# Will this change to a Trainium2 kernel pass its check?

The kernel runs 3 model parts in a row (ditxl, bertb, codegen350) on the 8 cores of one Trainium2 chip. It is written with Tile and Bass and kept as a source tree under src/, which a build step joins into one file. The check builds it, runs it in the instruction-level simulator with the race detector on, and compares the outputs with a reference. The source before the change passes.

## The change

~~~diff
--- a/src/bertb/config.py
+++ b/src/bertb/config.py
@@ -9,5 +9,5 @@
 B_V, B_O, G_A, B_A, B_DOWN, G_M, B_M, B_Q, B_K = 0, 6, 12, 18, 24, 30, 36, 42, 44
 C_GA, C_BA, C_UP, C_DOWN, ROWS = 46, 54, 62, 66, 74
 BROWS, WQKV, WO = 18, 20, 23
-WUP, WDN = (26, 28, 29, 30), (31, 32, 33, 35)
+WUP, WDN = (24, 25, 26, 27), (28, 30, 31, 32)
 
--- a/src/bertb/heads.py
+++ b/src/bertb/heads.py
@@ -2,10 +2,11 @@
 from src.bertb import config as c
 from src.bertb import qkv
 from src.ditxl.config import NT as N
-BASE = dict(pe=4 * N + 2, max=2 * N, row=2, exp=2 * N, pv=2, mix=4)
+BASE = dict(pe=4 * N + 4, max=2 * N, row=4, exp=2 * N, pv=2, mix=4)
+O_BANKS = (6, 7)
 def run(k):
     t, s, pe = k.t, k.s, k.pe
-    a = attn.Heads(c.NT, c.E, c.AUG, c.SCALE, qkv.BANKS, (6, 7), (t.b_qT0, t.b_qT1), (t.b_kT0, t.b_kT1), t.b_vA, t.b_pT, t.b_nmax, t.b_rec, t.b_mix, BASE)
+    a = attn.Heads(c.NT, c.E, c.AUG, c.SCALE, qkv.BANKS, O_BANKS, (t.b_qT0, t.b_qT1), (t.b_kT0, t.b_kT1), t.b_vA, t.b_pT, t.b_nmax, t.b_rec, t.b_mix, BASE)
     pe.wait_ge(s.bq_act, 2)
     pe.wait_ge(s.bq_dve, 2)
     for i in range(c.NT):
@@ -14,5 +15,6 @@
             pe.wait_ge(s.bq_act, 4)
         attn.s_tile(k, a, 0, i), attn.maximum(k, a, 0, i)
     pe.wait_ge(s.up_act, 10)
+    attn.row(k, a, 0, 0)
     attn.second_half(k, a)
 
--- a/src/codegen350/config.py
+++ b/src/codegen350/config.py
@@ -5,5 +5,5 @@
 EPS = 1e-5
 PIECE = 24
 GROUP = 8
-KEYS = (27, 34, 24, 25)
+KEYS = (34, 35, 29, 33)
 
--- a/src/common/attn.py
+++ b/src/common/attn.py
@@ -15,7 +15,7 @@
     elif h == 1 and i == 0:
         pe.wait_ge(s.at_max, b["max"] + n - 1)
     elif h == 1 and i == 1:
-        pe.wait_ge(s.at_row, b["row"] + 1)
+        pe.wait_ge(s.at_row, b["row"] + 1 + (n > 4))
     elif h == 1:
         pe.wait_ge(s.at_exp, b["exp"] + i - 1)
     r = i if h == 0 else n + 1 + 2 * i
@@ -26,28 +26,42 @@
 def maximum(k, a, h, i):
     s, dve, n = k.s, k.dve, a.n
     r = i if h == 0 else n + 1 + 2 * i
-    dve.wait_ge(s.at_pe, a.b["pe"] + r + 1)
+    dve.wait_ge(s.at_pe, a.b["pe"] + seen(a, r))
     dve.reduce_max(a.nmax[:, h * n + i : h * n + i + 1], slot(k, a, r)[:, : 128 * n], axis=AX.X, negate=True).then_inc(s.at_max, 1)
-def row(k, a, h):
+def parts(a):
+    return (0, 4, a.n) if a.n > 4 else (0, 0, a.n)
+def row(k, a, h, p):
     s, pe, n, b = k.s, k.pe, a.n, a.b
     r = n if h == 0 else 3 * n + 1
-    pe.wait_ge(s.at_max, b["max"] + n * (h + 1))
-    if h == 1:
+    first, last = parts(a)[p : p + 2]
+    if p == 0 and h == 0:
+        pe.wait_ge(s.at_max, b["max"] + n - 2)
+    elif p == 0:
         pe.wait_ge(s.at_exp, b["exp"] + n - 1)
+    if first == last:
+        return
+    pe.wait_ge(s.at_max, b["max"] + n * h + last)
     ps = slot(k, a, r)
-    for i in range(n):
-        last = pe.matmul(ps[a.aug : a.aug + 1, 128 * i : 128 * i + 128], a.nmax[:, h * n + i : h * n + i + 1], k.t.ident[:], start=True, stop=True)
-    last.then_inc(s.at_pe, 1)
-def empty_row(k, a, h, engine):
+    for i in range(first, last):
+        mm = pe.matmul(ps[a.aug : a.aug + 1, 128 * i : 128 * i + 128], a.nmax[:, h * n + i : h * n + i + 1], k.t.ident[:], start=True, stop=True)
+    mm.then_inc(s.at_pe, 1)
+def empty_row(k, a, h, p, engine):
     n = a.n
     r = n if h == 0 else 3 * n + 1
-    engine.wait_ge(k.s.at_pe, a.b["pe"] + r + 1)
-    out, ps = a.qT[h][a.aug : a.aug + 1, :], slot(k, a, r)[a.aug : a.aug + 1, : 128 * n]
-    (engine.copy(out, ps) if engine is k.act else engine.tensor_copy(out, ps)).then_inc(k.s.at_row, 1)
+    first, last = (128 * x for x in parts(a)[p : p + 2])
+    if first == last:
+        return
+    engine.wait_ge(k.s.at_pe, a.b["pe"] + seen(a, r) - 1 + (p == 1))
+    out, ps = a.qT[h][a.aug : a.aug + 1, first:last], slot(k, a, r)[a.aug : a.aug + 1, first:last]
+    done = engine.copy(out, ps) if engine is k.act else engine.tensor_copy(out, ps)
+    done.then_inc(k.s.at_row, 1)
+def seen(a, r):
+    more = a.n > 4
+    return r + 1 + more * ((r >= a.n) + (r >= 3 * a.n + 1))
 def t_tile(k, a, h, i):
     s, pe, n, b = k.s, k.pe, a.n, a.b
     if i == 0:
-        pe.wait_ge(s.at_row, b["row"] + h + 1)
+        pe.wait_ge(s.at_row, b["row"] + (h + 1) * (1 + (n > 4)))
     if h == 0:
         pe.wait_ge(s.at_max, b["max"] + n + i)
     elif i == 1:
@@ -62,7 +76,7 @@
 def exp(k, a, h, i):
     s, act, n = k.s, k.act, a.n
     r = n + 2 + 2 * i if h == 0 else 3 * n + 2 + i
-    act.wait_ge(s.at_pe, a.b["pe"] + r + 1)
+    act.wait_ge(s.at_pe, a.b["pe"] + seen(a, r))
     act.activation(a.pT[:, h, i, :], slot(k, a, r)[:, : 128 * n], ACT.Exp, scale=a.scale).then_inc(s.at_exp, 1)
 def pv(k, a, h, i):
     s, pe, n = k.s, k.pe, a.n
@@ -84,8 +98,8 @@
     dve.tensor_mul(a.mix[:, :, a.e * h : a.e * h + a.e], o[:, :, : a.e], a.rec[:].to_broadcast([128, n, a.e])).then_inc(s.at_mix, 1)
 def second_half(k, a):
     n = a.n
-    row(k, a, 0)
-    empty_row(k, a, 0, k.act)
+    row(k, a, 0, 1)
+    empty_row(k, a, 0, 1, k.act)
     for i in range(n):
         s_tile(k, a, 1, i)
         maximum(k, a, 1, i)
@@ -93,15 +107,18 @@
         exp(k, a, 0, i)
         if i:
             pv(k, a, 0, i - 1)
-    row(k, a, 1)
-    empty_row(k, a, 1, k.dve)
+    row(k, a, 1, 0)
+    empty_row(k, a, 1, 0, k.dve)
     pv(k, a, 0, n - 1)
-    finish(k, a, 0)
+    row(k, a, 1, 1)
+    empty_row(k, a, 1, 1, k.dve)
     for i in range(n):
         t_tile(k, a, 1, i)
         exp(k, a, 1, i)
         if i:
             pv(k, a, 1, i - 1)
+        else:
+            finish(k, a, 0)
     pv(k, a, 1, n - 1)
     finish(k, a, 1)
 
--- a/src/common/sems.py
+++ b/src/common/sems.py
@@ -1,6 +1,6 @@
 from src.common.stream import NAMES as STREAM
 DITXL = (
-    "w_q w_v b1_pe b1_dve rows_m rows_1 rows_d co_pe co_dve md_pe md_act md_dve md_h md_ha x_m1 x_m2 sd_pe sd_dve sd_act x_st ln_nm ln_ev ln_evd ln_tp qk_pe qk_act qk_dve qv_pe qv_act qt_pe qt_act qt_dve own_pe own_dve "
+    "w_q w_v b1_pe b1_dve rows_m rows_1 rows_d co_pe co_dve md_pe md_act md_dve md_h md_ha x_m1 x_m2 sd_st sd_ag sd_act ln_nm ln_ev ln_evd ln_tp qk_pe qk_act qk_dve qv_pe qv_act qt_pe qt_act qt_dve own_pe own_dve "
     "x_mix0 x_mix1 op_pe op_dve op_act x_h2_00 x_h2_01 x_h2_02 x_h2_10 x_h2_11 x_h2_12 up_pe up_act dn_pe dn_dve "
     "x_ff_00 x_ff_01 x_ff_02 x_ff_10 x_ff_11 x_ff_12 rd_pe rd_dve "
     "ro_pe ro_act x_y0_0 x_y0_1"
@@ -11,5 +11,5 @@
 CODEGEN350 = (
     "rows_c cr_pe cr_dve ck_pe ck_act ck_dve x_hand_c cl_pe cl_dve cl_act cq_pe cq_dve cq_act cs_pe cs_dve cs_act cf_pe cf_act cf_dve x_part x_out"
 ).split()
-NAMES = ["su_pool", "su_fix", "enda", "got0", "end", "got1", "late_q", "late_f", "late_v", "sent", "sent_ff", "sent0", "own0", "sent1", "own1", "at_pe", "at_max", "at_row", "at_exp", "at_pv", "at_mix", *DITXL, *BERTB, *CODEGEN350, *STREAM]
+NAMES = ["su_pool", "su_fix", "enda", "got0", "end", "got1", "end2", "late_q", "late_f", "late_v", "sent", "sent_ff", "sent0", "own0", "sent1", "own1", "at_pe", "at_max", "at_row", "at_exp", "at_pv", "at_mix", *DITXL, *BERTB, *CODEGEN350, *STREAM]
 
--- a/src/ditxl/config.py
+++ b/src/ditxl/config.py
@@ -11,5 +11,5 @@
 AUG = 96
 M1, M2 = 18, 36
 B_MOD, B_O, B_DOWN, B_V, B_UP, B_Q, B_K, ROWS = 0, 36, 45, 54, 63, 68, 70, 72
-XO, WM1, X, WK, WM2, WO, WUP, WDN, LOADS = 0, 2, 4, 10, 11, 13, 15, 16, 18
+WM1, X, WK, WO, WM2, XO, WUP, WDN, LOADS = 0, 2, 8, 9, 11, 13, 15, 16, 18
 
--- a/src/ditxl/heads.py
+++ b/src/ditxl/heads.py
@@ -1,4 +1,5 @@
 from src.common import attn
+from src.common.warm import warm
 from src.ditxl import config as c
 from src.ditxl import columns, mod, qkv
 def heads(k):
@@ -11,25 +12,31 @@
     bank = a.o_banks[1]
     qkv.tokens(k)
     columns.columns(k, 4)
-    columns.second_biases(k)
     qkv.turn(k, 0)
+    qkv.empty_turn(k, k.act, 0, 0), qkv.empty_turn(k, k.dve, 1, 0)
+    qkv.turn(k, 1)
+    qkv.empty_turn(k, k.act, 0, 1), qkv.empty_turn(k, k.act, 1, 1)
+    pe.wait_ge(s.qt_dve, 1)
+    tile(0)
     pe.wait_ge(s.co_dve, 1)
     qkv.v(k, 0)
-    pe.wait_ge(s.qt_act, 1)
-    pe.wait_ge(s.qt_dve, 1)
-    tile(0)
-    qkv.turn(k, 1)
-    qkv.v(k, 1)
     pe.wait_ge(s.qt_act, 2)
     tile(1)
-    pe.wait_ge(s.qt_dve, 2)
+    pe.wait_ge(s.qt_act, 3)
     tile(2)
+    qkv.v(k, 1)
+    tile(3)
     pe.wait_ge(s.qv_act, 2)
     mod.second_sums(k, bank)
-    tile(3)
     mod.second_rest(k, bank)
+    warm(k, a.o_banks[0], 1)
     tile(4)
+    columns.second_biases(k)
     mod.second_rows(k, bank)
+    attn.row(k, a, 0, 0)
+    attn.empty_row(k, a, 0, 0, k.act)
+    warm(k, a.o_banks[0], 2)
     tile(5)
+    warm(k, a.o_banks[0], 2)
     attn.second_half(k, a)
 
--- a/src/ditxl/ln1.py
+++ b/src/ditxl/ln1.py
@@ -1,15 +1,12 @@
 from src.common.kernel import ALU, BF
-from src.common.stream import RING
 from src.ditxl import config as c
+from src.ditxl.stats import moments, rstd
 def scale(k, j):
     t, s, dve = k.t, k.s, k.dve
-    i = c.X + j
-    dve.wait_ge(k.ring[i % RING], 16 * (i // RING + 1))
-    if j == 0:
-        dve.wait_ge(s.sd_act, 2)
+    dve.wait_ge(s.sd_act, 2 * j + 2)
     if j >= 3:
         dve.wait_ge(s.ln_tp, j - 2)
-    dve.tensor_scalar(t.d_xh[:, j % 3, :], t.d_x[:, j, :], t.d_mc[:, j, 0:1], t.d_rs[:, j : j + 1], ALU.subtract, ALU.mult).then_inc(s.ln_nm, 1)
+    dve.tensor_scalar(t.d_xh[:, j % 3, :], t.d_x[:, j, :], t.d_mv[:, j, 0:1], t.d_rs[:, j : j + 1], ALU.subtract, ALU.mult).then_inc(s.ln_nm, 1)
 def turn(k, j):
     t, s, pe = k.t, k.s, k.pe
     pe.wait_ge(s.ln_nm, j + 1)
@@ -29,4 +26,17 @@
     act.copy(out[:, 8, :], slot[:, 8, :]).then_inc(s.ln_ev, 1)
     dve.wait_ge(s.ln_tp, j + 1)
     dve.tensor_copy(out[:, 4:8, :], slot[:, 4:8, :]).then_inc(s.ln_evd, 1)
+def ln1(k, first, total):
+    moments(k, 0), rstd(k, 0)
+    first()
+    moments(k, 1), rstd(k, 1)
+    for j in range(c.NT):
+        scale(k, j), turn(k, j)
+        if j + 2 < c.NT:
+            moments(k, j + 2), rstd(k, j + 2)
+        if j:
+            empty(k, j - 1)
+        if j == c.NT - 2:
+            total()
+    empty(k, c.NT - 1)
 
--- a/src/ditxl/load.py
+++ b/src/ditxl/load.py
@@ -25,20 +25,19 @@
 ROW_DMAS = 8
 def first(k):
     t, g = k.t, lambda n: k.ins["ditxl_" + n]
-    x, xr = g("x").rearrange("(p j) d -> p j d", j=c.NT), g("x").rearrange("(h r l) d -> r h l d", h=2, r=8)
-    wm, one = g("w_mod"), 128 * c.M1
-    issue_by_rank(k, c.XO, 2, lambda r: [(t.d_xo[c.L * h : c.L * (h + 1), :], xr[r, h]) for h in range(2)])
+    x, wm, one = g("x").rearrange("(p j) d -> p j d", j=c.NT), g("w_mod"), 128 * c.M1
     issue(k, c.WM1, [(t.d_wm1[:], wm[0:128, :one]), (t.d_wm1b[:], wm[128:144, :one])])
     issue(k, c.X, [(t.d_x[:, j, :], x[:, j, :]) for j in range(c.NT)])
     issue(k, c.WK, [(t.d_wqkv[:, 1], g("w_k").rearrange("(k p) n -> p k n", p=128))])
 def second(k):
     t, g = k.t, lambda n: k.ins["ditxl_" + n]
     kp = lambda w: w.rearrange("(k p) n -> p k n", p=128)
-    wm, one = g("w_mod"), 128 * c.M1
+    wm, one, wo, wdn = g("w_mod"), 128 * c.M1, kp(g("w_o")), g("w_down")
+    xr = g("x").rearrange("(h r l) d -> r h l d", h=2, r=8)
+    issue(k, c.WO, [(t.d_wo[:, :5, :], wo[:, :5, :]), (t.d_wo[:, 5:, :], wo[:, 5:, :])])
     k.sp.wait_ge(k.s.md_h, 6)
     k.sp.wait_ge(k.s.md_ha, 3)
     issue(k, c.WM2, [(t.d_wm2[:], wm[0:128, one:]), (t.d_wm2b[:], wm[128:144, one:])])
-    wo, wdn = kp(g("w_o")), g("w_down")
-    issue(k, c.WO, [(t.d_wo[:, :5, :], wo[:, :5, :]), (t.d_wo[:, 5:, :], wo[:, 5:, :]), (t.d_wup[:], kp(g("w_up"))),
-                    (t.d_wdn[:, :4, :], kp(wdn[0:512, :])), (t.d_wdn[:64, 4, :], wdn[512:576, :])])
+    issue_by_rank(k, c.XO, 2, lambda r: [(t.d_xo[c.L * h : c.L * (h + 1), :], xr[r, h]) for h in range(2)])
+    issue(k, c.WUP, [(t.d_wup[:], kp(g("w_up"))), (t.d_wdn[:, :4, :], kp(wdn[0:512, :])), (t.d_wdn[:64, 4, :], wdn[512:576, :])])
 
--- a/src/ditxl/own.py
+++ b/src/ditxl/own.py
@@ -1,8 +1,11 @@
 from src.common.kernel import ALU, BF
+from src.common.stream import RING
 from src.ditxl import config as c
 def own_rows(k, bank):
     t, s, pe, dve = k.t, k.s, k.pe, k.dve
     pe.wait_ge(s.at_exp, 2 * c.NT)
+    for i in (c.XO, c.XO + 1):
+        pe.wait_ge(k.ring[i % RING], 16 * (i // RING + 1))
     ps = k.bank(bank, dt=BF)[:, : c.KC * 2 * c.L].rearrange("p (f h l) -> p f h l", h=2, l=c.L)
     for f in range(c.KC):
         last = pe.transpose(ps[:, f].rearrange("p h l -> p (h l)"), t.d_xo[:, 128 * f : 128 * f + 128], t.ident[: 2 * c.L, : 2 * c.L])
--- a/src/ditxl/plan.py
+++ b/src/ditxl/plan.py
@@ -13,8 +13,7 @@
         ("d_sh1", col, F32, "ln1", "qkv"), ("d_sc1", col, F32, "ln1", "qkv"),
         ("d_m2", [128, M2], F32, "qkv", "attn"), ("d_m2r", [M2, 128], F32, "qkv", "attn"),
         ("d_mod", [128, 4, KC], F32, "attn", "nout"), ("d_mbo", col, F32, "attn", "oproj"), ("d_mbd", col, F32, "attn", "nout"),
-        ("d_st", [2 * L, 3, 6], F32, "ln1", "ln1"), ("d_mv", [2 * L, 2], F32, "ln1", "ln1"), ("d_sr", [2, 2 * L], F32, "ln1", "ln1"),
-        ("d_sra", [2, 2, 8, L], F32, "load", "ln1"), ("d_mc", [128, NT, 2], F32, "ln1", "ln1"), ("d_rs", [128, NT], F32, "ln1", "ln1"),
+        ("d_st", [128, NT, 3, 6], F32, "ln1", "ln1"), ("d_mv", [128, NT, 2], F32, "ln1", "ln1"), ("d_rs", [128, NT], F32, "ln1", "ln1"),
         ("d_nmax", [128, 2 * NT], BF, "attn", "attn"), ("d_rec", [128, NT, 1], F32, "attn", "attn"),
     )
 def early(at):
--- a/src/ditxl/qkv.py
+++ b/src/ditxl/qkv.py
@@ -41,26 +41,27 @@
     act.wait_ge(s.qv_pe, u + 1)
     act.copy(t.d_vA[:, 3 * u : 3 * u + 3, :, : c.E], ps[:, :432].rearrange("p (i h e) -> p i h e", i=3, h=2)).then_inc(s.qv_act, 1)
 def turn(k, h):
-    t, s, pe, act, dve = k.t, k.s, k.pe, k.act, k.dve
+    t, s, pe = k.t, k.s, k.pe
     pe.wait_ge(s.qk_act, 3)
     pe.wait_ge(s.qk_dve, 3)
-    if h == 1:
-        pe.wait_ge(s.qt_act, 1)
     for i in range(2):
+        if (h, i) == (1, 1):
+            pe.wait_ge(s.qt_act, 1)
         ps = k.bank(TURN_BANK[h][i], 2)
         for n in range(c.NT):
             at = 144 * i + c.E * h
             last = pe.matmul(ps[: c.E, 128 * n : 128 * n + 128], t.d_qk[:, n, at : at + c.E], t.ident[:], start=True, stop=True)
         last.then_inc(s.qt_pe, 1)
-    q, kk = (t.d_qT0, t.d_qT1)[h], (t.d_kT0, t.d_kT1)[h]
-    col = lambda at: t.d_cols[: c.E, at + h : at + h + 1]
-    act.wait_ge(s.co_dve, 1)
-    act.wait_ge(s.su_fix, FIXED)
-    act.wait_ge(s.qt_pe, 2 * h + 1)
-    act.activation(q[: c.E, :], k.bank(TURN_BANK[h][0], 2)[: c.E, : c.T], ACT.Identity, bias=col(c.B_Q)).then_inc(s.qt_act, 1)
-    if h == 0:
-        dve.wait_ge(s.su_fix, FIXED)
-        dve.wait_ge(s.co_dve, 1)
-    dve.wait_ge(s.qt_pe, 2 * h + 2)
-    dve.tensor_scalar(kk[: c.E, :], k.bank(TURN_BANK[h][1], 2)[: c.E, : c.T], col(c.B_K), None, ALU.add).then_inc(s.qt_dve, 1)
+def empty_turn(k, engine, i, h):
+    t, s = k.t, k.s
+    out = ((t.d_qT0, t.d_qT1), (t.d_kT0, t.d_kT1))[i][h][: c.E, :]
+    at = (c.B_Q, c.B_K)[i] + h
+    ps, bias = k.bank(TURN_BANK[h][i], 2)[: c.E, : c.T], t.d_cols[: c.E, at : at + 1]
+    engine.wait_ge(s.co_dve, 1)
+    engine.wait_ge(s.su_fix, FIXED)
+    engine.wait_ge(s.qt_pe, 2 * h + i + 1)
+    if engine is k.act:
+        engine.activation(out, ps, ACT.Identity, bias=bias).then_inc(s.qt_act, 1)
+    else:
+        engine.tensor_scalar(out, ps, bias, None, ALU.add).then_inc(s.qt_dve, 1)
 
--- a/src/ditxl/stats.py
+++ b/src/ditxl/stats.py
@@ -1,39 +1,22 @@
-from src.common import exchange
 from src.common.kernel import ACT
 from src.common.setup import IDENT
 from src.common.stream import RING
 from src.ditxl import config as c
-def own(k, bank):
-    t, s, pe, dve = k.t, k.s, k.pe, k.dve
-    for i in (c.XO, c.XO + 1):
-        dve.wait_ge(k.ring[i % RING], 16 * (i // RING + 1))
+def moments(k, j):
+    t, s, dve = k.t, k.s, k.dve
+    i = c.X + j
+    dve.wait_ge(k.ring[i % RING], 16 * (i // RING + 1))
     for b in range(3):
-        last = dve.bn_stats(t.d_st[:, b, :], t.d_xo[:, 384 * b : 384 * b + 384])
-    last.then_inc(s.sd_dve, 1)
-    dve.wait_ge(s.sd_dve, 1)
-    dve.bn_aggr(t.d_mv[:], t.d_st[:]).then_inc(s.sd_dve, 1)
-    ps = k.bank(bank)[:2, : 2 * c.L]
-    pe.wait_ge(s.su_pool, IDENT + 1)
-    pe.wait_ge(s.sd_dve, 2)
-    pe.matmul(ps, t.d_mv[:], t.ident_f[: 2 * c.L, : 2 * c.L], start=True, stop=True).then_inc(s.sd_pe, 1)
-    dve.wait_ge(s.sd_pe, 1)
-    dve.tensor_copy(t.d_sr[:], ps).then_inc(s.sd_dve, 1)
-    k.pool.wait_ge(s.sd_dve, 3)
-    exchange.gather(k, t.d_sra[:], t.d_sr[:].rearrange("p (h l) -> p h l", h=2), s.x_st, "R p h l -> S p h R l")
-def columns(k, bank):
-    t, s, pe, dve, act = k.t, k.s, k.pe, k.dve, k.act
-    rows = t.d_sra[:].rearrange("p h r (a j) -> p (h r) a j", j=c.NT)
-    ps = k.bank(bank)[:, : 2 * c.NT]
-    pe.wait_ge(s.x_st, exchange.RECV)
-    pe.wait_ge(s.sd_dve, 3)
-    for j in range(c.NT):
-        last = pe.matmul(ps[:, 2 * j : 2 * j + 2], rows[:, :, :, j], t.ident_f[:2, :2], start=True, stop=True)
-    last.then_inc(s.sd_pe, 1)
-    dve.wait_ge(s.sd_pe, 2)
-    dve.tensor_copy(t.d_mc[:].rearrange("p j s -> p (j s)"), ps).then_inc(s.sd_dve, 1)
-    act.wait_ge(s.su_pool, IDENT + 3)
-    act.wait_ge(s.sd_dve, 4)
-    act.activation(t.d_rs[:], t.d_mc[:, :, 1], ACT.Ln, bias=t.eps6[:]).then_inc(s.sd_act, 1)
-    act.wait_ge(s.sd_act, 1)
-    act.activation(t.d_rs[:], t.d_rs[:], ACT.Exp, scale=-0.5).then_inc(s.sd_act, 1)
+        dve.bn_stats(t.d_st[:, j, b, :], t.d_x[:, j, 384 * b : 384 * b + 384]).then_inc(s.sd_st, 1)
+    dve.wait_ge(s.sd_st, 3 * j + 3)
+    dve.bn_aggr(t.d_mv[:, j, :], t.d_st[:, j, :, :]).then_inc(s.sd_ag, 1)
+def rstd(k, j):
+    t, s, act = k.t, k.s, k.act
+    out = t.d_rs[:, j : j + 1]
+    if j == 0:
+        act.wait_ge(s.su_pool, IDENT + 3)
+    act.wait_ge(s.sd_ag, j + 1)
+    act.activation(out, t.d_mv[:, j, 1:2], ACT.Ln, bias=t.eps6[:]).then_inc(s.sd_act, 1)
+    act.wait_ge(s.sd_act, 2 * j + 1)
+    act.activation(out, out, ACT.Exp, scale=-0.5).then_inc(s.sd_act, 1)
 
--- a/src/plan.py
+++ b/src/plan.py
@@ -42,6 +42,7 @@
 assert FREE >= 0, FREE
 BEFORE = {"c_row", "c_cs", "c_one", "c_csc", "c_swap", "c_rot"}
 BOTH = {"c_rot4", "c_hrow", "c_first", "c_fr", "c_bdn", "c_p", "c_k0", "c_k1", "c_k2", "c_k3", "c_ya", "c_nm"}
-LAST = {n for n, *_ in C_CONSTS + C_VALUES + C_WEIGHTS + C_WQKV + C_ACTS + K0 + K1 + K2 + K3 if n not in BEFORE} | {"ident", "ones", "eps5", "b_cols", "b_y", "b_out"}
+SUM = {"c_part", "c_pr", "c_blk", "c_y", "ident"}
+LAST = {n for n, *_ in C_CONSTS + C_VALUES + C_WEIGHTS + C_WQKV + C_ACTS + K0 + K1 + K2 + K3 if n not in BEFORE | SUM} | {"c_part"} | {"ident", "ones", "eps5", "b_cols", "b_y", "b_out"}
 FIRST = {n for n, *_ in PLAN if not n.startswith("c_")} - {"b_out"} | BEFORE | BOTH
 
--- a/src/schedule.py
+++ b/src/schedule.py
@@ -8,29 +8,20 @@
 from src.codegen350 import qkv as cqkv
 from src import stream_order as stream
 from src.codegen350.load import LATE
-from src.plan import FIRST, LAST
+from src.plan import FIRST, LAST, SUM
 from src.common import exchange, setup
 from src.common.warm import warm
-from src.ditxl import columns, down, heads, ln1, load, mod, oproj, out, own, qkv, stats, up
+from src.ditxl import columns, down, heads, ln1, load, mod, oproj, out, own, qkv, up
 BF, ACT = mybir.dt.bfloat16, mybir.ActivationFunctionType
 def start(k):
     k.act.preload_act_table_set("exp_and_others")
     setup.constants(k)
     load.early(k)
     qkv.fixed(k)
-    stats.own(k, 6)
     mod.silu(k, 7)
     k.act.preload_act_table_set("natural_log_exp_and_others")
-    columns.first_biases(k, 5)
-    mod.first(k, 7)
-    warm(k, 4, 8)
-    stats.columns(k, 6)
-    for j in range(7):
-        if j < 6:
-            ln1.scale(k, j), ln1.turn(k, j)
-        if j:
-            ln1.empty(k, j - 1)
-    mod.first_total(k, 7)
+    columns.first_biases(k, 6)
+    ln1.ln1(k, lambda: mod.first(k, 7), lambda: mod.first_total(k, 7))
     mod.apply_first(k)
 def ditxl(k):
     heads.run(k)
@@ -42,8 +33,6 @@
     warm(k, 7, 5)
     oproj.project(k, 0), oproj.ln2_start(k, 0), oproj.ln2_end(k, 0), oproj.send_h2(k, 0)
     oproj.project(k, 1)
-    keys.turns(k, 0, (1, 2, 3, 6))
-    keys.turned(k, k.pe, 4)
     up.up(k, 0, 0)
     oproj.ln2_start(k, 1)
     up.up(k, 0, 1)
@@ -65,6 +54,9 @@
     bheads.run(k)
     boproj.send_mix(k, 8)
     down.down(k, 1, 0, 5)
+    k.pe.wait_ge(k.s.at_mix, 8)
+    keys.turns(k, 0, (0, 4, 5))
+    keys.turned(k, k.pe, 3)
     boproj.project(k)
     down.down(k, 1, 5, 7)
     boproj.ln_start(k)
@@ -73,10 +65,10 @@
     k.act.preload_act_table(ACT.Gelu_apprx_tanh)
     ff.up(k), ff.residual(k)
     k.act.preload_act_table_set("natural_log_exp_and_others")
-    keys.turns(k, 4, (0, 6, 7))
+    keys.turns(k, 3, (0, 6, 7))
     ff.down(k)
     rot.ranks(k), rot.masks(k)
-    keys.turned(k, k.pe, 7)
+    keys.turned(k, k.pe, 6)
     ff.ln(k)
     cqkv.hand_over(k)
     k.pe.wait_ge(k.s.bd_act, 5)
@@ -89,7 +81,9 @@
     k.pe.wait_ge(k.s.bd_act, 5)
     k.pe.wait_ge(k.s.ro_act, 2)
     k.pe.wait_ge(k.s.cr_dve, rot.COLUMNS)
-    keys.turns(k, 7, (6, 7, 3, 4, 5))
+    keys.turns(k, 6, (6, 7, 3, 4, 5))
+    keys.turned(k, k.pe, 7)
+    keys.turns(k, 11, (6,))
 def codegen350(k):
     bout.rows(k)
     keys.turned(k, k.pe, 12)
@@ -101,7 +95,7 @@
     scores.exps(k)
     scores.values(k)
     cff.gelu(k)
-    cff.share(k), cff.finish(k)
+    cff.share(k)
 def program(k):
     tc, nc, s, t = k.tc, k.nc, k.s, k.t
     k.y0, k.y1 = nc.dram_tensor("y0_rows", [768, 1152], BF), nc.dram_tensor("y1_rows", [384, 768], BF)
@@ -126,10 +120,14 @@
     store((k.outs[0][:, :], k.y0[:, :]))
     with tc.tile_critical(name="codegen350", done={(s.end, 1): used(LAST) + [k.psum[:]], (s.got1, 1): [k.y1[:, :]]}):
         codegen350(k)
+        k.dve.memset(t.c_nm[:], 0.0).then_inc(s.end, 1)
         exchange.wait_rank0(k.sp, [s.x_y1_0], 1, s.sent1, s.own1)
         k.sp.nop().then_inc(s.got1, 1)
-        k.pool.wait_ge(s.x_out, exchange.RECV)
-        k.pool.wait_ge(s.sent, 17 * exchange.SENT)
-        k.pool.memset(t.c_nm[:], 0.0).then_inc(s.end, 1)
-    store((k.outs[1][:, :], k.y1[:, :]), (k.outs[2].rearrange("t (r f) -> t r f", r=8), t.c_y[:]))
+    store((k.outs[1][:, :], k.y1[:, :]))
+    with tc.tile_critical(name="sum", done={(s.end2, 1): used(SUM) + [k.psum[:]]}):
+        cff.finish(k)
+        k.sp.wait_ge(s.x_out, exchange.RECV)
+        k.sp.nop().then_inc(s.end2, 1)
+        k.pool.wait_ge(s.sent, 16 * exchange.SENT)
+    store((k.outs[2].rearrange("t (r f) -> t r f", r=8), t.c_y[:]))
 
--- a/src/stream_order.py
+++ b/src/stream_order.py
@@ -10,25 +10,27 @@
     b.rows(k)
     b.first(k)
     g.rows(k)
-    g.keys(k, 2), g.keys(k, 3)
+    b.up(k, 0), b.up(k, 1)
     wait(s.x_mix0, RECV)
     wait(s.at_pv, 2)
-    b.up(k, 0), g.keys(k, 0)
+    b.up(k, 2)
     wait(s.x_h2_02, RECV)
-    b.up(k, 1), b.up(k, 2)
+    b.up(k, 3), b.down(k, 0), g.keys(k, 2)
     wait(s.x_hand1, RECV)
     wait(s.op_pe, 10)
-    b.up(k, 3), b.down(k, 0), b.down(k, 1), b.down(k, 2)
+    b.down(k, 1), b.down(k, 2)
+    wait(s.x_bmix, RECV)
     wait(s.rd_pe, 3)
     b.down(k, 3)
-    wait(s.x_bmix, RECV)
+    g.keys(k, 3), g.keys(k, 0)
+    wait(s.bo_pe, 3)
+    g.qkv(k)
     wait(s.up_pe, 10)
     wait(s.dn_pe, 18)
     g.keys(k, 1)
-    wait(s.bo_pe, 3)
-    g.qkv(k)
     wait(s.bu_pe, 3)
     g.ff(k)
+    wait(s.x_hand_c, RECV)
     wait(s.bd_pe, 2)
     g.values(k, 0), g.values(k, 1)
     wait(s.rd_pe, 6)
~~~

## Review

The diff splits the row in src/common/attn.py through parts() and computes at_pe counts through seen(). This look reads lines 1 to 80 of the old file. Which PSUM slots do the S, row and T tiles take, and which wait frees each slot before it is rewritten?

~~~text
$ cat -n src/common/attn.py | sed -n '1,80p'
1	from src.common.kernel import ACT, ALU, AX
2	class Heads:
3	    def __init__(self, n, e, aug, scale, slots, o_banks, qT, kT, vA, pT, nmax, rec, mix, base):
4	        self.n, self.e, self.aug, self.scale, self.slots, self.o_banks = n, e, aug, scale, slots, o_banks
5	        self.qT, self.kT, self.vA, self.pT, self.nmax, self.rec, self.mix = qT, kT, vA, pT, nmax, rec, mix
6	        self.b = base
7	def slot(k, a, r):
8	    return k.bank(a.slots[r % 3], 2 if a.n > 4 else 1)
9	def spans(a):
10	    return [(x, min(512, 128 * a.n - x)) for x in range(0, 128 * a.n, 512)]
11	def s_tile(k, a, h, i):
12	    s, pe, n, b = k.s, k.pe, a.n, a.b
13	    if h == 0 and i >= 3:
14	        pe.wait_ge(s.at_max, b["max"] + i - 2)
15	    elif h == 1 and i == 0:
16	        pe.wait_ge(s.at_max, b["max"] + n - 1)
17	    elif h == 1 and i == 1:
18	        pe.wait_ge(s.at_row, b["row"] + 1)
19	    elif h == 1:
20	        pe.wait_ge(s.at_exp, b["exp"] + i - 1)
21	    r = i if h == 0 else n + 1 + 2 * i
22	    ps = slot(k, a, r)
23	    for x, w in spans(a):
24	        last = pe.matmul(ps[:, x : x + w], a.qT[h][:, 128 * i : 128 * i + 128], a.kT[h][:, x : x + w], start=True, stop=True)
25	    last.then_inc(s.at_pe, 1)
26	def maximum(k, a, h, i):
27	    s, dve, n = k.s, k.dve, a.n
28	    r = i if h == 0 else n + 1 + 2 * i
29	    dve.wait_ge(s.at_pe, a.b["pe"] + r + 1)
30	    dve.reduce_max(a.nmax[:, h * n + i : h * n + i + 1], slot(k, a, r)[:, : 128 * n], axis=AX.X, negate=True).then_inc(s.at_max, 1)
31	def row(k, a, h):
32	    s, pe, n, b = k.s, k.pe, a.n, a.b
33	    r = n if h == 0 else 3 * n + 1
34	    pe.wait_ge(s.at_max, b["max"] + n * (h + 1))
35	    if h == 1:
36	        pe.wait_ge(s.at_exp, b["exp"] + n - 1)
37	    ps = slot(k, a, r)
38	    for i in range(n):
39	        last = pe.matmul(ps[a.aug : a.aug + 1, 128 * i : 128 * i + 128], a.nmax[:, h * n + i : h * n + i + 1], k.t.ident[:], start=True, stop=True)
40	    last.then_inc(s.at_pe, 1)
41	def empty_row(k, a, h, engine):
42	    n = a.n
43	    r = n if h == 0 else 3 * n + 1
44	    engine.wait_ge(k.s.at_pe, a.b["pe"] + r + 1)
45	    out, ps = a.qT[h][a.aug : a.aug + 1, :], slot(k, a, r)[a.aug : a.aug + 1, : 128 * n]
46	    (engine.copy(out, ps) if engine is k.act else engine.tensor_copy(out, ps)).then_inc(k.s.at_row, 1)
47	def t_tile(k, a, h, i):
48	    s, pe, n, b = k.s, k.pe, a.n, a.b
49	    if i == 0:
50	        pe.wait_ge(s.at_row, b["row"] + h + 1)
51	    if h == 0:
52	        pe.wait_ge(s.at_max, b["max"] + n + i)
53	    elif i == 1:
54	        pe.wait_ge(s.at_exp, b["exp"] + n)
55	    elif i >= 3:
56	        pe.wait_ge(s.at_exp, b["exp"] + n + i - 2)
57	    r = n + 2 + 2 * i if h == 0 else 3 * n + 2 + i
58	    ps = slot(k, a, r)
59	    for x, w in spans(a):
60	        last = pe.matmul(ps[:, x : x + w], a.kT[h][:, 128 * i : 128 * i + 128], a.qT[h][:, x : x + w], start=True, stop=True)
61	    last.then_inc(s.at_pe, 1)
62	def exp(k, a, h, i):
63	    s, act, n = k.s, k.act, a.n
64	    r = n + 2 + 2 * i if h == 0 else 3 * n + 2 + i
65	    act.wait_ge(s.at_pe, a.b["pe"] + r + 1)
66	    act.activation(a.pT[:, h, i, :], slot(k, a, r)[:, : 128 * n], ACT.Exp, scale=a.scale).then_inc(s.at_exp, 1)
67	def pv(k, a, h, i):
68	    s, pe, n = k.s, k.pe, a.n
69	    pe.wait_ge(s.at_exp, a.b["exp"] + h * n + i + 1)
70	    w = a.e + 1
71	    o = k.bank(a.o_banks[h])
72	    for j in range(n):
73	        last = pe.matmul(o[:, w * j : w * j + w], a.pT[:, h, i, 128 * j : 128 * j + 128], a.vA[:, i, h, :w], start=i == 0 and j == 0, stop=i == n - 1, skip_group_check=True)
74	    if i == n - 1:
75	        last.then_inc(s.at_pv, 1)
76	def finish(k, a, h):
77	    s, dve, n, w = k.s, k.dve, a.n, a.e + 1
78	    o = k.bank(a.o_banks[h])[:, : n * w].rearrange("p (j w) -> p j w", w=w)
79	    dve.wait_ge(s.at_pv, a.b["pv"] + h + 1)
80	    if h == 1:
~~~

For h = 0, S tile i takes slots[i % 3], and the row tile (r = n) takes slots[0]; for h = 1, S tile i has r = n + 1 + 2 * i. maximum waits for pe base + r + 1, so the count follows PE issue order. The diff places attn.row(k, a, 0, 0) between tile(4) and tile(5) in src/ditxl/heads.py, while seen(a, 5) adds nothing. What do tile() and its surroundings there contain, and do they give another wait?

~~~text
$ cat -n src/ditxl/heads.py | sed -n '1,40p'
1	from src.common import attn
2	from src.ditxl import config as c
3	from src.ditxl import columns, mod, qkv
4	def heads(k):
5	    t = k.t
6	    zero = dict(pe=0, max=0, row=0, exp=0, pv=0, mix=0)
7	    return attn.Heads(c.NT, c.E, c.AUG, c.SCALE, (0, 2, 6), (4, 5), (t.d_qT0, t.d_qT1), (t.d_kT0, t.d_kT1), t.d_vA, t.d_pT, t.d_nmax, t.d_rec, t.d_mix, zero)
8	def run(k):
9	    a, s, pe = heads(k), k.s, k.pe
10	    tile = lambda i: (attn.s_tile(k, a, 0, i), attn.maximum(k, a, 0, i))
11	    bank = a.o_banks[1]
12	    qkv.tokens(k)
13	    columns.columns(k, 4)
14	    columns.second_biases(k)
15	    qkv.turn(k, 0)
16	    pe.wait_ge(s.co_dve, 1)
17	    qkv.v(k, 0)
18	    pe.wait_ge(s.qt_act, 1)
19	    pe.wait_ge(s.qt_dve, 1)
20	    tile(0)
21	    qkv.turn(k, 1)
22	    qkv.v(k, 1)
23	    pe.wait_ge(s.qt_act, 2)
24	    tile(1)
25	    pe.wait_ge(s.qt_dve, 2)
26	    tile(2)
27	    pe.wait_ge(s.qv_act, 2)
28	    mod.second_sums(k, bank)
29	    tile(3)
30	    mod.second_rest(k, bank)
31	    tile(4)
32	    mod.second_rows(k, bank)
33	    tile(5)
34	    attn.second_half(k, a)
~~~

The printed attn.py shows at_pe incremented by S, T and row matmuls, with one base per kernel part. The bases and the premature count at r = 5 depend on the complete list of writers. Who increments or waits for at_pe, at_max and at_row over the whole of src/, and what are NT and the banks?

~~~text
$ grep -rnE 'at_pe|at_max|at_row|\bNT\b.*=|BANKS? ?=|TURN_BANK ?=|attn\.' src
src/ditxl/down.py:5:BANKS = ((0, 4, 5), (1, 2, 3))
src/ditxl/down.py:6:SUM_BANKS = ((0, 4, 5), (1, 2, 3))
src/ditxl/config.py:3:NT = 6
src/ditxl/up.py:5:BANKS = (1, 2, 3, 6, 7)
src/ditxl/load.py:28:    x, xr = g("x").rearrange("(p j) d -> p j d", j=c.NT), g("x").rearrange("(h r l) d -> r h l d", h=2, r=8)
src/ditxl/qkv.py:4:TILE_BANK = (6, 7, 0, 1, 2, 3)
src/ditxl/qkv.py:5:V_BANK = (4, 5)
src/ditxl/qkv.py:6:TURN_BANK = ((6, 0), (2, 6))
src/ditxl/heads.py:7:    return attn.Heads(c.NT, c.E, c.AUG, c.SCALE, (0, 2, 6), (4, 5), (t.d_qT0, t.d_qT1), (t.d_kT0, t.d_kT1), t.d_vA, t.d_pT, t.d_nmax, t.d_rec, t.d_mix, zero)
src/ditxl/heads.py:10:    tile = lambda i: (attn.s_tile(k, a, 0, i), attn.maximum(k, a, 0, i))
src/ditxl/heads.py:34:    attn.second_half(k, a)
src/ditxl/out.py:4:BANKS = ((0, 4), (1, 2))
src/common/arena.py:4:BANK = 512
src/common/arena.py:5:BANKS = 8
src/common/attn.py:14:        pe.wait_ge(s.at_max, b["max"] + i - 2)
src/common/attn.py:16:        pe.wait_ge(s.at_max, b["max"] + n - 1)
src/common/attn.py:18:        pe.wait_ge(s.at_row, b["row"] + 1)
src/common/attn.py:25:    last.then_inc(s.at_pe, 1)
src/common/attn.py:29:    dve.wait_ge(s.at_pe, a.b["pe"] + r + 1)
src/common/attn.py:30:    dve.reduce_max(a.nmax[:, h * n + i : h * n + i + 1], slot(k, a, r)[:, : 128 * n], axis=AX.X, negate=True).then_inc(s.at_max, 1)
src/common/attn.py:34:    pe.wait_ge(s.at_max, b["max"] + n * (h + 1))
src/common/attn.py:40:    last.then_inc(s.at_pe, 1)
src/common/attn.py:44:    engine.wait_ge(k.s.at_pe, a.b["pe"] + r + 1)
src/common/attn.py:46:    (engine.copy(out, ps) if engine is k.act else engine.tensor_copy(out, ps)).then_inc(k.s.at_row, 1)
src/common/attn.py:50:        pe.wait_ge(s.at_row, b["row"] + h + 1)
src/common/attn.py:52:        pe.wait_ge(s.at_max, b["max"] + n + i)
src/common/attn.py:61:    last.then_inc(s.at_pe, 1)
src/common/attn.py:65:    act.wait_ge(s.at_pe, a.b["pe"] + r + 1)
src/common/sems.py:14:NAMES = ["su_pool", "su_fix", "enda", "got0", "end", "got1", "late_q", "late_f", "late_v", "sent", "sent_ff", "sent0", "own0", "sent1", "own1", "at_pe", "at_max", "at_row", "at_exp", "at_pv", "at_mix", *DITXL, *BERTB, *CODEGEN350, *STREAM]
src/bertb/config.py:2:KC, NT, L = 6, 3, 48
src/bertb/qkv.py:6:BANKS = (0, 4, 5)
src/bertb/qkv.py:69:    act.copy(t.b_vA[:, :, :, : c.E], ps.rearrange("p (i h e) -> p i h e", i=c.NT, h=2)).then_inc(s.bq_act, 1)
src/bertb/heads.py:8:    a = attn.Heads(c.NT, c.E, c.AUG, c.SCALE, qkv.BANKS, (6, 7), (t.b_qT0, t.b_qT1), (t.b_kT0, t.b_kT1), t.b_vA, t.b_pT, t.b_nmax, t.b_rec, t.b_mix, BASE)
src/bertb/heads.py:15:        attn.s_tile(k, a, 0, i), attn.maximum(k, a, 0, i)
src/bertb/heads.py:17:    attn.second_half(k, a)
src/bertb/out.py:4:BANK = 0
src/codegen350/qkv.py:5:BANKS = {"q": 0, "k": 4, "v": 5, "qr": 1, "kr": 2}
~~~

tile() is s_tile then maximum with zero bases; n = 6 and slots are (0, 2, 6), so tile 5 lies in banks 6 and 7. In the listed waiters and writers only attn.py names at_pe. Hazard 1: maximum(5) is met by row part 0. Do DVE lines of mod.second_rows wait for a later PE step?

~~~text
$ grep -rnE '^def |wait_ge|then_inc' src/ditxl/mod.py
6:def silu(k, bank):
8:    k.pe.wait_ge(s.su_pool, IDENT)
9:    k.pe.wait_ge(s.rows_m, 32)
11:    k.pe.transpose(ps, t.d_cond[:], t.ident[:2, :2]).then_inc(s.md_pe, 1)
12:    k.dve.wait_ge(s.md_pe, 1)
13:    k.dve.tensor_copy(t.d_cc[:], ps).then_inc(s.md_dve, 1)
14:    k.act.wait_ge(s.md_dve, 1)
15:    k.act.activation(t.d_th[:], t.d_cc[:], ACT.Tanh, scale=0.5).then_inc(s.md_act, 1)
16:    k.dve.wait_ge(s.md_dve, 1)
17:    k.dve.tensor_scalar(t.d_half[:], t.d_cc[:], 0.5, None, ALU.mult).then_inc(s.md_dve, 1)
18:    k.dve.wait_ge(s.md_dve, 2)
19:    k.dve.wait_ge(s.md_act, 1)
20:    k.dve.scalar_tensor_tensor(t.d_silu[:], t.d_th[:], 1.0, t.d_half[:], ALU.add, ALU.mult).then_inc(s.md_dve, 1)
21:def sums(k, ps, w, blocks, load):
23:    pe.wait_ge(k.ring[load % RING], 16 * (load // RING + 1))
24:    pe.wait_ge(s.md_dve, 3)
27:def rest(k, ps, w, n, load, mine, pe_at):
29:    pe.wait_ge(k.ring[load % RING], 16 * (load // RING + 1))
32:    last.then_inc(s.md_pe, 1)
33:    dve.wait_ge(s.md_pe, pe_at + 1)
34:    dve.tensor_copy(mine[:], ps[:, :n]).then_inc(s.md_dve, 1)
35:def rows(k, ps, n, mine, out, pe_at, dve_at):
37:    pe.wait_ge(s.md_dve, dve_at + 1)
38:    pe.wait_ge(s.su_pool, IDENT + 1)
39:    pe.matmul(ps[:n, :128], mine[:], t.ident_f[:], start=True, stop=True).then_inc(s.md_pe, 1)
40:    dve.wait_ge(s.md_pe, pe_at + 2)
41:    dve.tensor_copy(out[:], ps[:n, :128]).then_inc(s.md_dve, 1)
42:    k.pool.wait_ge(s.md_dve, dve_at + 2)
43:def total(k, bank, n, every, sem, dve_at):
45:    pe.wait_ge(sem, exchange.RECV)
46:    pe.wait_ge(s.md_dve, dve_at + 2)
49:    last.then_inc(s.md_pe, 1)
50:def first(k, bank):
56:def first_total(k, bank):
60:    dve.wait_ge(s.md_pe, 4)
61:    dve.wait_ge(s.b1_dve, 1)
62:    dve.tensor_add(t.d_sh1[:], ps[:, 0:9], t.d_b1[:, 0:9]).then_inc(s.md_dve, 1)
63:    dve.tensor_add(t.d_sc1[:], ps[:, 9:18], t.d_b1[:, 9:18]).then_inc(s.md_dve, 1)
64:def apply_first(k):
66:    dve.wait_ge(s.md_dve, 7)
(57 lines in all)
~~~

The diff moves second_biases of src/ditxl/columns.py to stand between tile(4) and mod.second_rows. What does it issue on PE and DVE, into which bank, and does any line there hold DVE until tile(5) is written?

~~~text
$ cat -n src/ditxl/columns.py | sed -n '1,60p'
1	from src.common.kernel import ALU, BF
2	from src.ditxl import config as c
3	from src.ditxl.load import ROW_DMAS
4	def first_biases(k, bank):
5	    t, s = k.t, k.s
6	    k.pe.wait_ge(s.rows_1, 16)
7	    ps = k.bank(bank, dt=BF)[:, : c.M1]
8	    k.pe.transpose(ps, t.d_rows1[:], t.ident[: c.M1, : c.M1]).then_inc(s.b1_pe, 1)
9	    k.dve.wait_ge(s.b1_pe, 1)
10	    k.dve.tensor_scalar(t.d_b1[:, 9:18], ps[:, 9:18], 1.0, None, ALU.add)
11	    k.dve.tensor_copy(t.d_b1[:, 0:9], ps[:, 0:9]).then_inc(s.b1_dve, 1)
12	def columns(k, bank):
13	    t, s = k.t, k.s
14	    k.pe.wait_ge(s.rows_d, 16 * ROW_DMAS)
15	    ps = k.bank(bank, dt=BF)[:, : c.ROWS]
16	    k.pe.transpose(ps, t.d_rows[:], t.ident[: c.ROWS, : c.ROWS]).then_inc(s.co_pe, 1)
17	    k.dve.wait_ge(s.co_pe, 1)
18	    k.dve.tensor_copy(t.d_cols[:], ps).then_inc(s.co_dve, 1)
19	def second_biases(k):
20	    t, s = k.t, k.s
21	    k.dve.wait_ge(s.co_dve, 1)
22	    k.dve.tensor_copy(t.d_bm[:], t.d_cols[:, 0:36]).then_inc(s.co_dve, 1)
23	    k.dve.wait_ge(s.co_dve, 2)
24	    k.dve.tensor_scalar(t.d_bm[:, 18:27], t.d_cols[:, 18:27], 1.0, None, ALU.add).then_inc(s.co_dve, 1)
~~~

The diff imports warm into src/ditxl/heads.py and issues it right before tile(5), on o_banks[0]. This look reads the helper. Does warm issue work on PE alone, and does it touch at_pe or hold DVE?

~~~text
$ grep -rnE . src/common/warm.py
1:def warm(k, bank, n):
2:    rhs = k.t.ident[:].unsqueeze(1).to_broadcast([128, 4, 128])
3:    for _ in range(n):
4:        k.pe.matmul(k.bank(bank), k.t.ident[:], rhs, start=True, stop=True)
~~~

The diff re-orders the weight stream, changes KEYS, WUP and WDN, and cuts LAST; src/ditxl/plan.py changes the sizes of tiles. Hazard 2: a slot of the stream overlaps a live tile or is loaded before its reader is done. Where does src/plan.py place the tiles and which slots do the keys share?

~~~text
$ cat -n src/plan.py | sed -n '1,50p'
1	from concourse import mybir
2	from src.common.arena import BASE, END, run
3	from src.bertb import plan as b
4	from src.codegen350 import plan as c
5	from src.ditxl import plan as d
6	BF, F32 = mybir.dt.bfloat16, mybir.dt.float32
7	f, z = "load", "cout"
8	CONST, at = run(
9	    0,
10	    ("ident", [128, 128], BF, f, z), ("ones", [128, 128], BF, f, z), ("ident_f", [128, 128], F32, f, z), ("eps6", [128, 1], F32, f, z), ("eps5", [128, 1], F32, f, z),
11	)
12	D_COLS, at = d.columns(at)
13	B_COLS, at = b.columns(at)
14	C_CONSTS, EARLY_AT = c.consts(at)
15	EARLY, MIDDLE_AT = d.early(EARLY_AT)
16	D_FF, b_ff_at = d.ff(EARLY_AT)
17	B_FF, k0_at = b.ff(b_ff_at)
18	K0, k0_end = c.key(k0_at, 0, "oproj")
19	B_ROUND0, _ = b.over_round0(EARLY_AT)
20	C_RECEIVED, _ = c.received(EARLY_AT + 2 * 6912)
21	V01, v01_end = c.values(EARLY_AT, (0, 1))
22	V23, values_end = c.values(EARLY_AT + 3 * 6912, (2, 3), c.LAST)
23	C_VALUES = C_RECEIVED + V01 + V23
24	C_WEIGHTS, weights_end = c.weights(b_ff_at)
25	MIDDLE, ROWS_AT = d.middle(MIDDLE_AT)
26	ff_at = MIDDLE_AT + 20736
27	B_OVER_WO, over_wo_end = b.over_wo(MIDDLE_AT)
28	B_OVER_FF, k1_at = b.over_ff(ff_at)
29	K1, k1_end = c.key(k1_at, 1, "boproj")
30	ROWS, FIRST_AT = d.rows(ROWS_AT)
31	B_ACTS, acts_end = b.acts(ROWS_AT)
32	B_FIRST, k2_at = b.first(FIRST_AT)
33	C_WQKV, _ = c.wqkv(FIRST_AT)
34	C_ACTS, c_acts_end = c.acts(FIRST_AT + 13824)
35	K2, k3_at = c.key(k2_at, 2, "load")
36	K3, end = c.key(k3_at, 3, "load")
37	PLAN = CONST + D_COLS + B_COLS + C_CONSTS + EARLY + D_FF + B_FF + C_VALUES + C_WEIGHTS + MIDDLE + B_ROUND0 + B_OVER_WO + B_OVER_FF
38	PLAN += C_WQKV + ROWS + B_ACTS + B_FIRST + C_ACTS + K0 + K1 + K2 + K3
39	FREE = END - BASE - end
40	assert v01_end <= EARLY_AT + 2 * 6912 and values_end <= b_ff_at and k0_end <= MIDDLE_AT and weights_end <= k0_at and over_wo_end <= ff_at and k1_end <= ROWS_AT
41	assert c_acts_end <= k2_at and acts_end <= FIRST_AT, (c_acts_end - k2_at, acts_end - FIRST_AT)
42	assert FREE >= 0, FREE
43	BEFORE = {"c_row", "c_cs", "c_one", "c_csc", "c_swap", "c_rot"}
44	BOTH = {"c_rot4", "c_hrow", "c_first", "c_fr", "c_bdn", "c_p", "c_k0", "c_k1", "c_k2", "c_k3", "c_ya", "c_nm"}
45	LAST = {n for n, *_ in C_CONSTS + C_VALUES + C_WEIGHTS + C_WQKV + C_ACTS + K0 + K1 + K2 + K3 if n not in BEFORE} | {"ident", "ones", "eps5", "b_cols", "b_y", "b_out"}
46	FIRST = {n for n, *_ in PLAN if not n.startswith("c_")} - {"b_out"} | BEFORE | BOTH
~~~

The diff re-orders the waits between stream loads in src/stream_order.py. Hazard 3: a load on the queue may wait for a consumer that itself needs a later load, a deadlock. What is the present order, and which loads come ahead of up_pe, dn_pe and bo_pe?

~~~text
$ grep -rnE . src/stream_order.py
1:from src.bertb import load as b
2:from src.codegen350 import load as g
3:from src.common.exchange import RECV
4:from src.ditxl import load as d
5:def before_codegen(k):
6:    s, wait = k.s, k.sp.wait_ge
7:    d.first(k)
8:    d.rows(k)
9:    d.second(k)
10:    b.rows(k)
11:    b.first(k)
12:    g.rows(k)
13:    g.keys(k, 2), g.keys(k, 3)
14:    wait(s.x_mix0, RECV)
15:    wait(s.at_pv, 2)
16:    b.up(k, 0), g.keys(k, 0)
17:    wait(s.x_h2_02, RECV)
18:    b.up(k, 1), b.up(k, 2)
19:    wait(s.x_hand1, RECV)
20:    wait(s.op_pe, 10)
21:    b.up(k, 3), b.down(k, 0), b.down(k, 1), b.down(k, 2)
22:    wait(s.rd_pe, 3)
23:    b.down(k, 3)
24:    wait(s.x_bmix, RECV)
25:    wait(s.up_pe, 10)
26:    wait(s.dn_pe, 18)
27:    g.keys(k, 1)
28:    wait(s.bo_pe, 3)
29:    g.qkv(k)
30:    wait(s.bu_pe, 3)
31:    g.ff(k)
32:    wait(s.bd_pe, 2)
33:    g.values(k, 0), g.values(k, 1)
34:    wait(s.rd_pe, 6)
35:    wait(s.sent_ff, 96)
36:    g.values(k, 2), g.values(k, 3), g.out(k)
~~~

Hazard 1: columns.py:21-24 waits only for co_dve, warm.py is PE alone, and mod.py:33 and 40 wait for md_pe steps; none in these lines waits for tile 5. Hazard 3 stays open: the ring indices in the diff. How does each load issue and wait on its ring index?

~~~text
$ grep -rnE 'RING|WUP|WDN|KEYS|c\.PIECE|def issue|def keys|issue\(' src
src/ditxl/down.py:3:from src.common.stream import RING
src/ditxl/down.py:11:            for i in (c.WDN, c.WDN + 1):
src/ditxl/down.py:12:                pe.wait_ge(k.ring[i % RING], 16 * (i // RING + 1))
src/ditxl/stats.py:4:from src.common.stream import RING
src/ditxl/stats.py:9:        dve.wait_ge(k.ring[i % RING], 16 * (i // RING + 1))
src/ditxl/config.py:14:XO, WM1, X, WK, WM2, WO, WUP, WDN, LOADS = 0, 2, 4, 10, 11, 13, 15, 16, 18
src/ditxl/mod.py:4:from src.common.stream import RING
src/ditxl/mod.py:23:    pe.wait_ge(k.ring[load % RING], 16 * (load // RING + 1))
src/ditxl/mod.py:29:    pe.wait_ge(k.ring[load % RING], 16 * (load // RING + 1))
src/ditxl/up.py:3:from src.common.stream import RING
src/ditxl/up.py:9:        pe.wait_ge(k.ring[c.WUP % RING], 16 * (c.WUP // RING + 1))
src/ditxl/up.py:16:        if p == c.PIECES - 1:
src/ditxl/up.py:18:    if p < c.PIECES - 1:
src/ditxl/load.py:31:    issue(k, c.WM1, [(t.d_wm1[:], wm[0:128, :one]), (t.d_wm1b[:], wm[128:144, :one])])
src/ditxl/load.py:32:    issue(k, c.X, [(t.d_x[:, j, :], x[:, j, :]) for j in range(c.NT)])
src/ditxl/load.py:33:    issue(k, c.WK, [(t.d_wqkv[:, 1], g("w_k").rearrange("(k p) n -> p k n", p=128))])
src/ditxl/load.py:40:    issue(k, c.WM2, [(t.d_wm2[:], wm[0:128, one:]), (t.d_wm2b[:], wm[128:144, one:])])
src/ditxl/load.py:42:    issue(k, c.WO, [(t.d_wo[:, :5, :], wo[:, :5, :]), (t.d_wo[:, 5:, :], wo[:, 5:, :]), (t.d_wup[:], kp(g("w_up"))),
src/ditxl/qkv.py:2:from src.common.stream import RING
src/ditxl/qkv.py:19:    pe.wait_ge(k.ring[c.WK % RING], 16 * (c.WK // RING + 1))
src/ditxl/ln1.py:2:from src.common.stream import RING
src/ditxl/ln1.py:7:    dve.wait_ge(k.ring[i % RING], 16 * (i // RING + 1))
src/ditxl/oproj.py:4:from src.common.stream import RING
src/ditxl/oproj.py:30:            pe.wait_ge(k.ring[i % RING], 16 * (i // RING + 1))
src/ditxl/oproj.py:55:    for p in range(c.PIECES):
src/common/stream.py:1:RING = 8
src/common/stream.py:2:NAMES = [f"stream{i}" for i in range(RING)]
src/common/stream.py:3:def issue(k, first, loads):
src/common/stream.py:5:        if i >= RING:
src/common/stream.py:6:            k.sp.wait_ge(k.ring[i % RING], 16 * (i // RING))
src/common/stream.py:7:        k.sp.dma_start(dst, src).then_inc(k.ring[i % RING], 16)
src/common/stream.py:8:def issue_by_rank(k, first, count, loads_of):
src/common/stream.py:10:        if i >= RING:
src/common/stream.py:11:            k.sp.wait_ge(k.ring[i % RING], 16 * (i // RING))
src/common/stream.py:14:            k.sp.dma_start(dst, src).then_inc(k.ring[i % RING], 16)
src/bertb/ff.py:3:from src.common.stream import RING
src/bertb/ff.py:20:                n = c.WUP[m // 6]
src/bertb/ff.py:22:                pe.wait_ge(k.ring[n % RING], 16 * (n // RING + 1))
src/bertb/ff.py:39:            n = c.WDN[n]
src/bertb/ff.py:40:            pe.wait_ge(k.ring[n % RING], 16 * (n // RING + 1))
(58 lines in all)
~~~

The grep of mod.py was cut off at line 66, in apply_first. The remaining doubt in hazard 1 is the exact PE and DVE order of second_sums, second_rest and second_rows. Do their counts put the last DVE wait before row part 0?

~~~text
$ cat -n src/ditxl/mod.py | sed -n '20,86p'
20	    k.dve.scalar_tensor_tensor(t.d_silu[:], t.d_th[:], 1.0, t.d_half[:], ALU.add, ALU.mult).then_inc(s.md_dve, 1)
21	def sums(k, ps, w, blocks, load):
22	    t, s, pe = k.t, k.s, k.pe
23	    pe.wait_ge(k.ring[load % RING], 16 * (load // RING + 1))
24	    pe.wait_ge(s.md_dve, 3)
25	    for b in blocks:
26	        pe.matmul(ps[:, b : b + 1], w[:, 128 * b : 128 * b + 128], t.d_silu[:, 0:1], start=b == 0, stop=False, skip_group_check=True)
27	def rest(k, ps, w, n, load, mine, pe_at):
28	    t, s, pe, dve = k.t, k.s, k.pe, k.dve
29	    pe.wait_ge(k.ring[load % RING], 16 * (load // RING + 1))
30	    for b in range(n):
31	        last = pe.matmul(ps[:, b : b + 1], w[:, 128 * b : 128 * b + 128], t.d_silu[:16, 1:2], start=False, stop=True, skip_group_check=True)
32	    last.then_inc(s.md_pe, 1)
33	    dve.wait_ge(s.md_pe, pe_at + 1)
34	    dve.tensor_copy(mine[:], ps[:, :n]).then_inc(s.md_dve, 1)
35	def rows(k, ps, n, mine, out, pe_at, dve_at):
36	    t, s, pe, dve = k.t, k.s, k.pe, k.dve
37	    pe.wait_ge(s.md_dve, dve_at + 1)
38	    pe.wait_ge(s.su_pool, IDENT + 1)
39	    pe.matmul(ps[:n, :128], mine[:], t.ident_f[:], start=True, stop=True).then_inc(s.md_pe, 1)
40	    dve.wait_ge(s.md_pe, pe_at + 2)
41	    dve.tensor_copy(out[:], ps[:n, :128]).then_inc(s.md_dve, 1)
42	    k.pool.wait_ge(s.md_dve, dve_at + 2)
43	def total(k, bank, n, every, sem, dve_at):
44	    t, s, pe = k.t, k.s, k.pe
45	    pe.wait_ge(sem, exchange.RECV)
46	    pe.wait_ge(s.md_dve, dve_at + 2)
47	    for r in range(8):
48	        last = pe.matmul(k.bank(bank)[:, :n], every[:, r, :], t.ident_f[:n, :n], start=r == 0, stop=r == 7)
49	    last.then_inc(s.md_pe, 1)
50	def first(k, bank):
51	    t, ps = k.t, k.bank(bank)
52	    sums(k, ps, t.d_wm1, range(c.M1), c.WM1)
53	    rest(k, ps, t.d_wm1b, c.M1, c.WM1 + 1, t.d_m1, 1)
54	    rows(k, ps, c.M1, t.d_m1, t.d_m1r, 1, 3)
55	    exchange.gather(k, t.d_m1a[:], t.d_m1r[:], k.s.x_m1, "R b f -> S b R f")
56	def first_total(k, bank):
57	    t, s, dve = k.t, k.s, k.dve
58	    total(k, bank, c.M1, t.d_m1a, s.x_m1, 3)
59	    ps = k.bank(bank)
60	    dve.wait_ge(s.md_pe, 4)
61	    dve.wait_ge(s.b1_dve, 1)
62	    dve.tensor_add(t.d_sh1[:], ps[:, 0:9], t.d_b1[:, 0:9]).then_inc(s.md_dve, 1)
63	    dve.tensor_add(t.d_sc1[:], ps[:, 9:18], t.d_b1[:, 9:18]).then_inc(s.md_dve, 1)
64	def apply_first(k):
65	    t, s, dve, act = k.t, k.s, k.dve, k.act
66	    dve.wait_ge(s.md_dve, 7)
67	    dve.wait_ge(s.ln_ev, c.NT)
68	    dve.wait_ge(s.ln_evd, c.NT)
69	    act.wait_ge(s.md_dve, 7)
70	    act.wait_ge(s.ln_ev, c.NT)
71	    act.wait_ge(s.ln_evd, c.NT)
72	    for j in range(c.KC):
73	        sc, sh = t.d_sc1[:, j : j + 1], t.d_sh1[:, j : j + 1]
74	        if j % 3 == 2:
75	            act.activation(t.d_hT[:, j, :], t.d_xT[:, j, :], ACT.Identity, bias=sh, scale=sc).then_inc(s.md_ha, 1)
76	        else:
77	            dve.tensor_scalar(t.d_hT[:, j, :], t.d_xT[:, j, :], sc, sh, ALU.mult, ALU.add).then_inc(s.md_h, 1)
78	def second_sums(k, bank):
79	    sums(k, k.bank(bank), k.t.d_wm2, range(c.M2), c.WM2)
80	def second_rest(k, bank):
81	    rest(k, k.bank(bank), k.t.d_wm2b, c.M2, c.WM2 + 1, k.t.d_m2, 4)
82	def second_rows(k, bank):
83	    t = k.t
84	    rows(k, k.bank(bank), c.M2, t.d_m2, t.d_m2r, 4, 7)
85	    exchange.gather(k, t.d_m2a[:], t.d_m2r[:], k.s.x_m2, "R b f -> S b R f")
86	def second_total(k, bank):
~~~

Hazard 2 stays open: src/plan.py:14-36 stacks tiles from EARLY_AT and MIDDLE_AT. This look reads src/ditxl/plan.py, whose ln1 tiles d_st and d_mv grow in the diff. Where do these and the d_qk and weight tiles lie?

~~~text
$ grep -rnE . src/ditxl/plan.py
1:from concourse import mybir
2:from src.common.arena import run
3:from src.ditxl.config import D, E, KC, L, M1, M2, NT, ROWS, T
4:BF, F32 = mybir.dt.bfloat16, mybir.dt.float32
5:def columns(at):
6:    col = [128, KC]
7:    return run(
8:        at,
9:        ("d_rows", [ROWS, 128], BF, "load", "ln1"), ("d_cols", [128, ROWS], F32, "ln1", "nout"), ("d_bm", [128, M2], F32, "ln1", "attn"),
10:        ("d_rows1", [M1, 128], BF, "load", "ln1"), ("d_b1", [128, M1], F32, "ln1", "ln1"), ("d_cond", [2, 128], BF, "load", "ln1"), ("d_cc", [128, 2], F32, "ln1", "ln1"),
11:        ("d_th", [128, 2], F32, "ln1", "ln1"), ("d_half", [128, 2], F32, "ln1", "ln1"), ("d_silu", [128, 2], BF, "ln1", "attn"),
12:        ("d_m1", [128, M1], F32, "ln1", "ln1"), ("d_m1r", [M1, 128], F32, "ln1", "ln1"),
13:        ("d_sh1", col, F32, "ln1", "qkv"), ("d_sc1", col, F32, "ln1", "qkv"),
14:        ("d_m2", [128, M2], F32, "qkv", "attn"), ("d_m2r", [M2, 128], F32, "qkv", "attn"),
15:        ("d_mod", [128, 4, KC], F32, "attn", "nout"), ("d_mbo", col, F32, "attn", "oproj"), ("d_mbd", col, F32, "attn", "nout"),
16:        ("d_st", [2 * L, 3, 6], F32, "ln1", "ln1"), ("d_mv", [2 * L, 2], F32, "ln1", "ln1"), ("d_sr", [2, 2 * L], F32, "ln1", "ln1"),
17:        ("d_sra", [2, 2, 8, L], F32, "load", "ln1"), ("d_mc", [128, NT, 2], F32, "ln1", "ln1"), ("d_rs", [128, NT], F32, "ln1", "ln1"),
18:        ("d_nmax", [128, 2 * NT], BF, "attn", "attn"), ("d_rec", [128, NT, 1], F32, "attn", "attn"),
19:    )
20:def early(at):
21:    x, at = run(at, ("d_x", [128, NT, D], BF, "load", "ln1"), ("d_xh", [128, 3, D], BF, "ln1", "ln1"))
22:    p, _ = run(x[0][3], ("d_pT", [128, 2, NT, T], BF, "attn", "attn"))
23:    qk, _ = run(x[0][3], ("d_qk", [128, NT, 288], BF, "qkv", "qkv"))
24:    xt, at = run(at, ("d_xT", [128, KC, T], BF, "ln1", "ln1"), ("d_wm1", [128, 128 * M1], BF, "load", "ln1"), ("d_wm1b", [16, 128 * M1], BF, "load", "ln1"))
25:    w, _ = run(xt[0][3], ("d_wm2", [128, 128 * M2], BF, "qkv", "attn"), ("d_wm2b", [16, 128 * M2], BF, "qkv", "attn"))
26:    rest, at = run(
27:        at,
28:        ("d_hT", [128, KC, T], BF, "ln1", "qkv"), ("d_wqkv", [128, 3, KC, 144], BF, "load", "qkv"),
29:        *((f"d_{n}T{h}", [128, T], BF, "load", "attn") for n in "qk" for h in range(2)), ("d_vA", [128, NT, 2, E + 1], BF, "load", "attn"),
30:    )
31:    return x + p + qk + xt + w + rest, at
32:def middle(at):
33:    return run(at, ("d_wo", [128, KC, D], BF, "load", "oproj"), ("d_wup", [128, KC, 576], BF, "load", "battn"), ("d_wdn", [128, 5, D], BF, "load", "nout"))
34:def rows(at):
35:    ch, f = [128, 2, KC, L], "oproj"
36:    first, mid = run(
37:        at,
38:        ("d_mix", [128, NT, 144], BF, "attn", "attn"), ("d_mr", [L, 2, 8, 144], BF, "load", f), ("d_xo", [2 * L, D], BF, "load", f),
39:        ("d_xb", ch, F32, "attn", f), ("d_mT", ch, BF, f, f), ("d_rb", ch, BF, f, f), ("d_c", ch, BF, f, f),
40:        ("d_sq", ch, BF, f, f), ("d_rstd", [128, 2, L], F32, f, f), ("d_t", ch, BF, f, f),
(54 lines in all)
~~~

mod.py:37-41 puts the last DVE wait at md_pe 6, ahead of row part 0, so hazard 1 fires. Hazard 2: src/ditxl/plan.py:16-17 drops d_sr, d_sra and d_mc and enlarges d_st and d_mv. Hazard 3: stream.py:3-7 reuses a ring semaphore after 16 * (i // RING). Do the loads of codegen350 take indices that match the new order?

~~~text
$ grep -rnE 'def |issue|late|KEYS|wait_ge' src/codegen350/load.py
1:from src.common.stream import issue
3:def rows(k):
7:def piece(k, name, i, tile):
10:def keys(k, i):
11:    issue(k, c.KEYS[i], [piece(k, "k_past", i, (k.t.c_k0, k.t.c_k1, k.t.c_k2, k.t.c_k3)[i])])
12:LATE = {"late_q": 48, "late_f": 32, "late_v": 96}
13:def qkv(k):
15:        k.sp.dma_start(k.t.c_wqkv[:, i], k.ins["codegen350_w_" + n].rearrange("(k p) n -> p k n", p=128)).then_inc(k.s.late_q, 16)
16:def ff(k):
19:        k.sp.dma_start(dst[:], k.ins["codegen350_w_" + n].rearrange("(k p) n -> p k n", p=128)).then_inc(k.s.late_f, 16)
20:def values(k, i):
21:    k.sp.dma_start(*piece(k, "v_past", i, (k.t.c_v0, k.t.c_v1, k.t.c_v2, k.t.c_v3)[i])).then_inc(k.s.late_v, 16)
22:def out(k):
25:        k.sp.dma_start(k.t.c_wo[64 * i : 64 * i + 64], src).then_inc(k.s.late_v, 16)
~~~

src/codegen350/load.py:10-21 shows key pieces on ring indices and qkv, ff and values on semaphores late_q, late_f, late_v, so those do not shift the ring; the loads of bertb were not read, so ring order stays open. Question for the run: does the unordered read of score tile 5 decide it?

## Verdict

1. Change: src/ditxl/heads.py issues row part 0 before tile(5), and attn.maximum waits for base + seen(a, r).
2. Before: tiles 0 to 5 were PE increments 1 to 6 of at_pe (attn.py:25), base 0 (heads.py:6), and maximum(5) waited for 5 + 1 = 6, its own tile.
3. Now: tiles 0 to 4 give 5, row part 0 gives 6, tile 5 gives 7. seen(a, 5) is 5 + 1 + 0, as 5 < n = 6, so the DVE wait for 6 is met by the row. empty_row part 0 waits for 8 - 1 = 7, which is later than needed and harmless.
4. No other wait saves it: second_biases waits for co_dve (columns.py:21-24), second_rows ends at md_pe 6 (mod.py:39-41), before the row in PE order; warm.py is PE only. s_tile(5) waits for at_max 3 (attn.py:14), not for maximum(5).
5. Hence the DVE reduce_max of slots[5 % 3], banks 6 and 7, is unordered with the PE writes of tile 5: a data race.
6. bertb has n = 3, parts (0, 0, 3): part 0 issues no matmul, and the at_pe counts above the base stay.
7. The row slot: part 0 waits for at_max 4, so tile 3 in slots[0] is read; closed.
8. Open: SBUF FREE, stream ring order (stream.py:5-7), the keys moved past bertb heads, and the new sum section. Likely these hold; the race weighs most.

Forecast: data race.

## The check

~~~text
tile_stack_ditxl_bertb_codegen350.py: 43 modules, 1776 lines
E   concourse.bass_interp.WorkerRaceCondition: Worker process crashed during simulation: 1 (exit code 1), 2 (exit code 1), 3 (exit code 1), 4 (exit code 1), 5 (exit code 1), 6 (exit code 1), 7 (exit code 1), 8 (exit code 1)
E   Worker 1 raised bass_rust.PsumBankConflict: PSUM bank conflict (core 0): DVE READ(banks) and the earlier PE WRITE(banks) both use PSUM bank 6, partitions 0-31, and nothing orders them: the earlier instruction is PE instruction #325 and engine DVE is only synchronized with PE instructions through #322. Two engines may not access one 2048-byte PSUM bank within the same 32-partition quadrant at the same time, reads included and whether or not their bytes overlap (here partitions 0-127 on PE and 0-127 on DVE): the bank is one single-ported RAM per partition and the hardware does not arbitrate. On trn2 the NEFF runs to completion and NRT reports TRAINIUM_NC_ERROR_TYPE_PSUM_COLLISION (NRT_EXEC_COMPLETED_WITH_ERR, code 1004), a colliding read can return corrupted data and a colliding Activation or DVE write is mostly dropped; measured for every pairing of a PE write, an Activation read or write and a DVE read or write in one block, clean across quadrants and across banks. Order the two with a semaphore wait, or put them on different banks. (neuron-cc's scheduler fences such pairs, in a 
E   Prior Instruction I-2136 :  PE Matmult wait:S[at_max]>=3 out=[dt.float32@banks_set+3072:[[4096, 128], [1, 512]]] in=[dt.bfloat16@timed_kernel/d_kT0_150_set:[[768, 128], [1, 512]], dt.bfloat16@timed_kernel/d_qT0_148_set+640:[[768, 128], [1, 128]]] start_tensor_calc=True stop_tensor_calc=True tile_size=(128, 128) tile_position=(0, 0)  layer=timed_kernel
E   Current Instruction I-2139 : DVE TensorReduce wait:S[at_pe]>=6 out=[dt.bfloat16@timed_kernel/d_nmax_121_set+5:[[12, 128], [1, 1]]] in=[dt.float32@banks_set+3072:[[4096, 128], [1, 768]]] op=AluOpType.max axis=AxisListType.X negate=True  update:S[at_max]++1 layer=timed_kernel
E   Prior WRITE AP: PhysicalAccessPattern(ap=[[4096, 128], [1, 512]], offset=3072, dtype=dt.float32, dynamic_ap_info=None, memref='banks', memsetref='banks_set', shape_register=None, bass_ap=None)
E   Current READ AP: PhysicalAccessPattern(ap=[[4096, 128], [1, 768]], offset=3072, dtype=dt.float32, dynamic_ap_info=None, memref='banks', memsetref='banks_set', shape_register=None, bass_ap=None)
E   Prior Instruction Traceback:
E     File "test_sim_stack_ditxl_bertb_codegen350.py", line 1161, in test_tile_stack_ditxl_bertb_codegen350
E       _rtest()
E     File "test_sim_stack_ditxl_bertb_codegen350.py", line 867, in test_tile_stack_ditxl_bertb_codegen350
E       _ret = tile_stack_ditxl_bertb_codegen350_kernel(tc, ins, outs)
E     File "src/main.py:27, in tile_stack_ditxl_bertb_codegen350_kernel
E       schedule__program(k)
E     File "src/schedule.py:114, in schedule__program
E       schedule__ditxl(k)
E     File "src/schedule.py:27, in schedule__ditxl
E       ditxl_heads__run(k)
E     File "src/ditxl/heads.py:39, in ditxl_heads__run
E       tile(5)
E     File "src/ditxl/heads.py:11, in <lambda>
E       tile = lambda i: (common_attn__s_tile(k, a, 0, i), common_attn__maximum(k, a, 0, i))
E     File "src/common/attn.py:24, in common_attn__s_tile
E       last = pe.matmul(ps[:, x : x + w], a.qT[h][:, 128 * i : 128 * i + 128], a.kT[h][:, x : x + w], start=True, stop=True)
E   Current Instruction Traceback:
E     File "test_sim_stack_ditxl_bertb_codegen350.py", line 1161, in test_tile_stack_ditxl_bertb_codegen350
E       _rtest()
E     File "test_sim_stack_ditxl_bertb_codegen350.py", line 867, in test_tile_stack_ditxl_bertb_codegen350
E       _ret = tile_stack_ditxl_bertb_codegen350_kernel(tc, ins, outs)
E     File "src/main.py:27, in tile_stack_ditxl_bertb_codegen350_kernel
E       schedule__program(k)
E     File "src/schedule.py:114, in schedule__program
E       schedule__ditxl(k)
E     File "src/schedule.py:27, in schedule__ditxl
E       ditxl_heads__run(k)
E     File "src/ditxl/heads.py:39, in ditxl_heads__run
E       tile(5)
E     File "src/ditxl/heads.py:11, in <lambda>
E       tile = lambda i: (common_attn__s_tile(k, a, 0, i), common_attn__maximum(k, a, 0, i))
E     File "src/common/attn.py:30, in common_attn__maximum
E       dve.reduce_max(a.nmax[:, h * n + i : h * n + i + 1], common_attn__slot(k, a, r)[:, : 128 * n], axis=common_kernel__AX.X, negate=True).then_inc(s.at_max, 1)
E   (The other workers' errors are in this exception's `raised`, and on stderr.)
1 failed
~~~

## Finding the cause

The run confirmed the forecast: the DVE TensorReduce waits for at_pe >= 6 and reads bank 6 without order after the PE matmul of tile 5. Question for this patch: does issuing tile(5) before row part 0, as seen() counts them, cure the conflict and leave every other part of the change sound?

The message names a PSUM bank conflict in bank 6: the DVE reduce_max of tile 5 (src/common/attn.py:30, wait at_pe >= 6) against the PE matmul of tile 5 (src/common/attn.py:24), both issued by tile(5) at src/ditxl/heads.py:39. The base is 0. Tiles 0 to 4 bring at_pe to 5, and the new attn.row(k, a, 0, 0), placed before tile(5), brings it to 6; tile 5 brings it to 7. seen(a, 5) gives 5 + 1 = 6, since it adds the extra part only from r = n = 6 on, so row part 0 meets the wait. empty_row part 0 waits for 8 - 1 = 7, which is the row's own count only if tile 5 is issued first. The helper counts and the issue order in heads.py disagree.

~~~diff
--- a/src/ditxl/heads.py
+++ b/src/ditxl/heads.py
@@ -33,10 +33,10 @@
     tile(4)
     columns.second_biases(k)
     mod.second_rows(k, bank)
+    warm(k, a.o_banks[0], 2)
+    tile(5)
     attn.row(k, a, 0, 0)
     attn.empty_row(k, a, 0, 0, k.act)
     warm(k, a.o_banks[0], 2)
-    tile(5)
-    warm(k, a.o_banks[0], 2)
     attn.second_half(k, a)
 
~~~

Tile 5 becomes at_pe 6, row part 0 becomes 7 and row part 1 becomes 8, matching all waits of seen() and empty_row. The bank 6 conflict should go away. The check likely passes; the unread ring order and memory placement are the remaining risk.

~~~text
tile_stack_ditxl_bertb_codegen350.py: 43 modules, 1776 lines
Relative error of output 0 in the simulator: 2.491e-03
Relative error of output 1 in the simulator: 5.698e-03
Relative error of output 2 in the simulator: 7.306e-03
1 passed
~~~

The fix was run again with one part left out at a time (lines of the changed kernel):
- src/ditxl/heads.py:36: needed; without it: E   concourse.bass_interp.DeadlockException: Deadlock detected!
- src/ditxl/heads.py:39: needed; without it: E   concourse.bass_interp.WorkerRaceCondition: Worker process crashed during simulation: 1 (exit code 1), 2 (exit code 1), 3 (exit code 1), 4 (exit code 1), 5 (exit code 1), 6 (exit code 1), 7 (exit c

## Why

In src/ditxl/heads.py the change issued row part 0 before tile(5). In src/common/attn.py, seen(a, 5) is 6, and tiles 0 to 4 plus row part 0 already bring at_pe to 6, so the DVE reduce_max of tile 5 could pass its wait before the PE matmuls of tile 5 were done, which bring at_pe to 7. The first run reported a PSUM bank conflict in bank 6, DVE read against PE write. With tile(5) issued first and row part 0 after it, the check passed; that patch also moved a warm call.

Where the DVE reduce_max of tile 5 waited for a computed count of at_pe, the check failed when row part 0 supplied that count before the PE matmuls of tile 5, and held when the issue order matched the counts, as it did in the source before the change.

Read before the verdict: src/common/attn.py:1-80, src/ditxl/heads.py:1-40, src/ditxl/columns.py:1-60, src/plan.py:1-50, src/ditxl/mod.py:20-86.
